# Will this change to a Trainium2 kernel pass its check?

The kernel runs 3 model parts in a row (beit, dsv2, gptneo) on the 8 cores of one Trainium2 chip. It is written with Tile and Bass and kept as a source tree under src/, which a build step joins into one file. The check builds it, runs it in the instruction-level simulator with the race detector on, and compares the outputs with a reference. The source before the change passes.

## The change

~~~diff
--- a/src/beit/attention.py
+++ b/src/beit/attention.py
@@ -18,17 +18,23 @@
         for n in tiles:
             q = slice(n // 2 * 128, n // 2 * 128 + 128)
             nc.tensor.matmul(arena.bank(SCORES[n % 4]), t.qT[own[n % 2], q], t.kT[own[n % 2], :], start=False, stop=True).then_inc(s.pe, 1)
-    def mix(_):
+    def mix(i):
+        q = slice(i * 128, (i + 1) * 128)
+        if i == 0:
+            nc.tensor.wait_ge(s.act, of_v[1])
         for r in range(4):
             for h in range(2):
-                mm = nc.tensor.matmul(arena.banks[4][own[h], :], t.v[:, r, own[h]], t.pt[:, h, r, :], start=r == 0, stop=r == 3)
+                mm = nc.tensor.matmul(arena.banks[4][own[h], q], t.v[:, r, own[h]], t.pt[:, h, r, q], start=r == 0, stop=r == 3)
         mm.then_inc(s.pe, 1)
-    def leave(_):
-        nc.scalar.activation(t.mixT[:], arena.bank(4), ACT.Identity, bias=c.cols_a[:, bv:bv + 1], scale=1.0).then_inc(s.act, 1)
+    def leave(i):
+        q = slice(i * 128, (i + 1) * 128)
+        nc.scalar.activation(t.mixT[:, q], arena.bank(4)[:, q], ACT.Identity, bias=c.cols_a[:, bv:bv + 1], scale=1.0).then_inc(s.act, 1)
+    of_v = []
     nc.tensor.wait_ge(s.dve, at[2] - 1)
     nc.tensor.wait_ge(s.act, at[1])
     at, left = attend(nc, arena, c, s, at, [512] * 8, SCORES, 2, scores, t.p, t.small[:, 8:40], (3, 7),
-                      lambda n: t.pt[:, n % 2, :, n // 2 * 128:n // 2 * 128 + 128], (0, 2, 4, 6), {0: (8, (6, 7))}, mix, leave,
-                      None, lambda n, pe, act: values(nc, arena, t, s, n, pe, act))
+                      lambda n: t.pt[:, n % 2, :, n // 2 * 128:n // 2 * 128 + 128], (0, 2, 4, 6),
+                      {0: (5, (0, 1)), 1: (6, (2, 3)), 2: (7, (4, 5)), 3: (8, (6, 7))}, mix, leave,
+                      (5, 6), lambda n, pe, act: values(nc, arena, t, s, n, pe, act, of_v))
     return at
 
--- a/src/beit/qkv.py
+++ b/src/beit/qkv.py
@@ -31,17 +31,21 @@
     nc.scalar.wait_ge(s.dve, dve + 1)
     nc.scalar.activation(t.kT[:], arena.bank(5), ACT.Identity, bias=c.cols_a[:, bk:bk + 1], scale=1.0).then_inc(s.act, 1)
     return pe + 4, act + 1, dve + 3, pool
-def values(nc, arena, t, s, r, pe, act):
+def values(nc, arena, t, s, r, pe, act, of_v):
     if r == 0:
         load = NUMBER["beit.wv"]
         nc.tensor.wait_ge(s.ring[load % RING], 16 * (load // RING + 1))
-    if r > 3:
+    if r == 4:
+        nc.scalar.wait_ge(s.pe, of_v[0])
+        nc.scalar.copy(t.v[:, :, :], arena.bank(5).rearrange("p (r e) -> p r e", r=4)).then_inc(s.act, 1)
+        of_v.append(act + 1)
+        return pe, act + 1
+    if r > 4:
         return pe, act
     mm = accumulate(nc, arena.bank(5)[:, r * 128:(r + 1) * 128], ((t.hT[:, k, r * 128:(r + 1) * 128], t.wv[:, k, :]) for k in range(8)))
     if r < 3:
         return pe, act
     mm.then_inc(s.pe, 1)
-    nc.scalar.wait_ge(s.pe, pe + 1)
-    nc.scalar.copy(t.v[:, :, :], arena.bank(5).rearrange("p (r e) -> p r e", r=4)).then_inc(s.act, 1)
-    return pe + 1, act + 1
+    of_v.append(pe + 1)
+    return pe + 1, act
 
--- a/src/beit/stages.py
+++ b/src/beit/stages.py
@@ -13,8 +13,13 @@
     nc.scalar.preload_act_table_set("natural_log_exp_and_others")
     done = {}
     with k.tc.tile_critical(name="loads_in", done=done):
+        consts.load_first(nc, c, s, k.ins)
         k.load(done, "beit.x0", "beit.hank1")
+        consts.load_columns(nc, c, s, k.ins)
         k.on_sp = nc.sync.partition_id()
+        nc.sync.nop().then_inc(s.sp, 1)
+        nc.scalar.nop().then_inc(s.act, 1)
+        done.update({(s.sp, 10): [c.rows_a[:], c.rows_b[:]], (s.act, 1): [c.first[:]]})
     with k.tc.tile_critical(name="pid_dve", done={(s.dve, 1): []}):
         k.on_dve = nc.vector.partition_id()
         nc.vector.nop().then_inc(s.dve, 1)
@@ -23,19 +28,18 @@
     with k.tc.tile_critical(name="own", done=done):
         out_proj.choose(nc, c, t, s, k.on_dve)
         done[(s.dve, 2)] = [t.sel[:], c.eye[:]]
-        k.pid = nc.gpsimd.partition_id()
-        nc.gpsimd.nop().then_inc(s.pool, 1)
-        done[(s.pool, 1)] = []
 def vectors(k):
     arena, c, s, t, done = k.arena, k.c, k.s, k.b, {}
     with k.tc.tile_critical(name="beit_vec", done=done):
         at = out_proj.vectors(k.nc, arena, c, t, s)
         settle(done, s, at, [t.lsa, t.lsr, t.bls, c.cols_a, c.ones, arena.banks[3]])
 def own_rows(k):
-    t, done = k.b, {}
+    nc, s, t, done = k.nc, k.s, k.b, {}
     with k.tc.tile_critical(name="beit_own", done=done):
-        out_proj.own_rows(k.nc, k.arena, t).then_inc(k.s.pe, 1)
-        done[(k.s.pe, 1)] = [t.sel[:], t.x[:], k.arena.banks[5][:]]
+        out_proj.own_rows(nc, k.arena, t).then_inc(s.pe, 1)
+        k.pid = nc.gpsimd.partition_id()
+        nc.gpsimd.nop().then_inc(s.pool, 1)
+        done.update({(s.pe, 1): [t.sel[:], t.x[:], k.arena.banks[5][:]], (s.pool, 1): []})
 def attention(k):
     nc, tc, arena, c, s, t = k.nc, k.tc, k.arena, k.c, k.s, k.b
     done = {}
@@ -45,8 +49,6 @@
         sp = stream.own(nc, s, done, dsv2_loads.own_tiles(k.d, k.ins, k.on_sp), k.d.wkvo, sp)
         k.load(done, "beit.wo", "dsv2.grow", sp)
         warm(nc, arena, c, 5, 12)
-        consts.load_first(nc, c, s, k.ins)
-        consts.load_columns(nc, c, s, k.ins)
         at = norm_in.run(nc, arena, c, t, s)
         done.update({(s.dve, at[2] + 1): [c.cols_a[:]], (s.dve, at[2] + 3): [c.cols_b[:]]})
         at = qkv.run(nc, arena, c, t, s, at)
@@ -64,7 +66,7 @@
         done = {}
         with tc.tile_critical(name="beit_out", done=done):
             nc.sync.wait_ge(s.pe, 1)
-            k.load(done, "beit.wdn", "dsv2.wg2")
+            k.load(done, "beit.wdn", "dsv2.lift")
             warm(nc, arena, c, 6, 8)
             at = out_proj.project(nc, arena, c, t, s)
             warm(nc, arena, c, 6, 8)
@@ -81,7 +83,7 @@
         done = {}
         with tc.tile_critical(name="beit_mlp", done=done):
             nc.sync.wait_ge(s.pe, 1)
-            k.load(done, "dsv2.wg0", "dsv2.wg0")
+            k.load(done, "dsv2.wg0", "gptneo.k1")
             warm(nc, arena, c, 6, 6)
             at = mlp.up(nc, arena, c, t, s)
             done[(s.pe, at[0])] = [t.wup[:], *[x[:] for x in mlp.landing(t)]]
--- a/src/common/consts.py
+++ b/src/common/consts.py
@@ -49,7 +49,7 @@
     for group, rows, sem in (("a", c.rows_a, s.cols_a), ("b", c.rows_b, s.cols_b)):
         at = 0
         for key, n in COLUMNS[group]:
-            nc.scalar.dma_start(rows[at:at + n, :], ins[key][:].rearrange("(k p) -> k p", p=P)).then_inc(sem, 16)
+            nc.sync.dma_start(rows[at:at + n, :], ins[key][:].rearrange("(k p) -> k p", p=P)).then_inc(sem, 16)
             at += n
 def load_first(nc, c, s, ins):
     for n, key in enumerate(("beit_g_a", "beit_b_a")):
--- a/src/common/order.py
+++ b/src/common/order.py
@@ -2,9 +2,9 @@
     "beit.x0", "beit.x1", "beit.x2", "beit.x3", "beit.wq", "beit.wk", "beit.wv", "beit.hank0", "beit.hank1",
     "dsv2.wqr", "beit.wo", "beit.wup",
     "beit.bor", "beit.lsr", "dsv2.cos", "dsv2.sin", "dsv2.grow",
-    "beit.wdn", "dsv2.lift", "dsv2.wg2",
-    "dsv2.wg0",
-    "gptneo.k0", "gptneo.k1", "dsv2.wo", "dsv2.wu0", "dsv2.wu2",
+    "beit.wdn", "dsv2.lift",
+    "dsv2.wg0", "dsv2.wo", "gptneo.k0", "gptneo.k1",
+    "dsv2.wu0", "dsv2.wg2", "dsv2.wu2",
     "dsv2.wg1", "dsv2.wu1", "dsv2.sg1", "dsv2.su1", "dsv2.wd0", "dsv2.wd1", "dsv2.wd2", "dsv2.wd3",
     "gptneo.wq", "gptneo.wk", "gptneo.wv", "gptneo.v0", "gptneo.v1", "gptneo.wo",
 )
--- a/src/common/softmax.py
+++ b/src/common/softmax.py
@@ -44,8 +44,8 @@
                 pe += form((n + 1) // group + ahead - 1)
             if fill is not None:
                 pe, act = fill(n, pe, act)
-            if idle is not None:
-                warm(nc, arena, c, idle, 1)
+            if idle is not None and n >= idle[1]:
+                warm(nc, arena, c, idle[0], 1)
         for h, ready in due:
             nc.scalar.wait_ge(s.pe, ready)
             leave(h)
@@ -71,6 +71,8 @@
             if n == last:
                 for i in tiles:
                     nc.tensor.wait_ge(*evac[i])
+                if h - 1 in left:
+                    nc.tensor.wait_ge(s.act, left[h - 1])
                 mix(h)
                 pe += 1
                 due.append((h, pe))
--- a/src/dsv2/stages.py
+++ b/src/dsv2/stages.py
@@ -14,8 +14,6 @@
     with tc.collective(replica_groups=EVERY, shared_outs=[x[:] for x in (t.lat, t.mix0, t.mix1)], sems=3) as cc:
         done = {}
         with tc.tile_critical(name="dsv2_entry", done=done):
-            nc.sync.wait_ge(s.pe, 3)
-            k.load(done, "gptneo.k0", "dsv2.wu2")
             warm(nc, arena, c, 4, 8)
             at = latents.norm(nc, arena, c, t, s)
             query.piece(nc, arena, t, 0)
@@ -32,6 +30,8 @@
         beit.rows(k)
         done = {}
         with tc.tile_critical(name="dsv2_mix", done=done):
+            nc.sync.wait_ge(s.pe, 1)
+            k.load(done, "dsv2.wu0", "dsv2.wu2")
             at = lift.run(nc, arena, c, t, s, k.on_dve)
             at, first = mix.run(nc, arena, c, t, s, at)
             done[(s.act, first)] = [t.mixs0[:]]
~~~

## Review

The diff changes beit/stages.py most: loads_in now carries the constant loads, and the ring loads move. Which critical blocks surround the moved loads, which semaphores do they wait on, and which done entries did they hold before the change?

~~~text
$ cat -n src/beit/stages.py | sed -n '1,80p'
1	from src.beit import attention as mix
2	from src.beit import finish, loads, mlp, norm_in, out_proj, qkv
3	from src.common import consts, stream
4	from src.common.exchange import EVERY, gather, scatter
5	from src.common.sems import settle
6	from src.common.warm import warm
7	from src.dsv2 import loads as dsv2_loads
8	from src.dsv2 import start as dsv2
9	def flat(x):
10	    return x[:].rearrange("p r k c -> p r (k c)")
11	def start(k):
12	    nc, c, s, t, d = k.nc, k.c, k.s, k.b, k.d
13	    nc.scalar.preload_act_table_set("natural_log_exp_and_others")
14	    done = {}
15	    with k.tc.tile_critical(name="loads_in", done=done):
16	        k.load(done, "beit.x0", "beit.hank1")
17	        k.on_sp = nc.sync.partition_id()
18	    with k.tc.tile_critical(name="pid_dve", done={(s.dve, 1): []}):
19	        k.on_dve = nc.vector.partition_id()
20	        nc.vector.nop().then_inc(s.dve, 1)
21	    consts.build(nc, c)
22	    done = {}
23	    with k.tc.tile_critical(name="own", done=done):
24	        out_proj.choose(nc, c, t, s, k.on_dve)
25	        done[(s.dve, 2)] = [t.sel[:], c.eye[:]]
26	        k.pid = nc.gpsimd.partition_id()
27	        nc.gpsimd.nop().then_inc(s.pool, 1)
28	        done[(s.pool, 1)] = []
29	def vectors(k):
30	    arena, c, s, t, done = k.arena, k.c, k.s, k.b, {}
31	    with k.tc.tile_critical(name="beit_vec", done=done):
32	        at = out_proj.vectors(k.nc, arena, c, t, s)
33	        settle(done, s, at, [t.lsa, t.lsr, t.bls, c.cols_a, c.ones, arena.banks[3]])
34	def own_rows(k):
35	    t, done = k.b, {}
36	    with k.tc.tile_critical(name="beit_own", done=done):
37	        out_proj.own_rows(k.nc, k.arena, t).then_inc(k.s.pe, 1)
38	        done[(k.s.pe, 1)] = [t.sel[:], t.x[:], k.arena.banks[5][:]]
39	def attention(k):
40	    nc, tc, arena, c, s, t = k.nc, k.tc, k.arena, k.c, k.s, k.b
41	    done = {}
42	    with tc.tile_critical(name="beit_in", done=done):
43	        nc.sync.wait_ge(s.pe, 1)
44	        sp = k.load(done, "dsv2.wqr", "dsv2.wqr")
45	        sp = stream.own(nc, s, done, dsv2_loads.own_tiles(k.d, k.ins, k.on_sp), k.d.wkvo, sp)
46	        k.load(done, "beit.wo", "dsv2.grow", sp)
47	        warm(nc, arena, c, 5, 12)
48	        consts.load_first(nc, c, s, k.ins)
49	        consts.load_columns(nc, c, s, k.ins)
50	        at = norm_in.run(nc, arena, c, t, s)
51	        done.update({(s.dve, at[2] + 1): [c.cols_a[:]], (s.dve, at[2] + 3): [c.cols_b[:]]})
52	        at = qkv.run(nc, arena, c, t, s, at)
53	        at = mix.run(nc, arena, c, t, s, at)
54	        settle(done, s, at, [t.x, t.h, t.hT, t.stats, t.aggr, t.small, t.wq, t.wk, t.wv, t.qT, t.kT, t.v, t.p, t.pt, t.mixT, t.hank,
55	                             t.gb, c.eye, c.flip, c.ones, c.first, c.rows_a, c.rows_b, c.eps6, *arena.banks])
56	def feed_forward(k):
57	    nc, tc, arena, c, s, t = k.nc, k.tc, k.arena, k.c, k.s, k.b
58	    land = [t.mixr, *mlp.landing(t), t.yall0, t.yall1, t.yall2, t.yall3, k.d.hT, k.d.rall, k.d.wkv]
59	    with tc.collective(replica_groups=EVERY, shared_outs=[x[:] for x in land], sems=15) as cc:
60	        scatter(cc, 0, t.mixr[:], t.mixT[:], "R p (S c) -> S p R c")
61	        own_rows(k)
62	        vectors(k)
63	        dsv2.fold_query(k)
64	        done = {}
65	        with tc.tile_critical(name="beit_out", done=done):
66	            nc.sync.wait_ge(s.pe, 1)
67	            k.load(done, "beit.wdn", "dsv2.wg2")
68	            warm(nc, arena, c, 6, 8)
69	            at = out_proj.project(nc, arena, c, t, s)
70	            warm(nc, arena, c, 6, 8)
71	            at = out_proj.norm(nc, arena, c, t, s, at)
72	            done.update({(s.act, at[1] - 1): [t.hs0[:]], (s.dve, at[2] - 1): [t.hs1[:]], (s.act, at[1]): [t.hs2[:]], (s.dve, at[2]): [t.hs3[:]]})
73	            at = out_proj.turn_residual(nc, arena, c, t, s, at)
74	            settle(done, s, at, [t.mixr, t.wo, t.lsa, t.bor, t.x1, t.stats, t.aggr, t.small, t.hn, t.x1bT, t.bls, c.eye, c.eye32, c.halves, c.ones,
75	                                 c.cols_a, c.eps6, *[arena.banks[i] for i in (0, 2, 3, 4, 5, 6, 7)]])
76	        for p, (dst, src) in enumerate(zip(mlp.landing(t), (t.hs0, t.hs1, t.hs2, t.hs3))):
77	            gather(cc, (1, 2, 13, 14)[p], flat(dst), src[:].rearrange("p k c -> p (k c)"), hold=p == 3)
78	        dsv2.tables(k)
79	        dsv2.fold_own(k)
80	        gather(cc, 12, k.d.wkv[:], k.d.wkvs[:])
~~~

The loads_in block holds only the ring load and a partition_id before the change; beit_in held load_first and load_columns, and beit_in waits on s.pe 1 on the sync queue first. Taken from k.load and s.sp in the diff: where do s.sp, RING, k.load, NUMBER, ORDER and the ring semaphores get set and waited on?

~~~text
$ grep -rnE 's\.sp\b|RING|def load|ORDER|\.ring\b|\.load\(|s\.cols_|s\.first|stream\.' src
src/gptneo/attention.py:3:from src.common.sems import RING
src/gptneo/attention.py:29:        nc.tensor.wait_ge(s.ring[load % RING], 16 * (load // RING + 1))
src/gptneo/weights.py:3:from src.common.sems import RING
src/gptneo/weights.py:7:    nc.tensor.wait_ge(s.ring[load % RING], 16 * (load // RING + 1))
src/gptneo/out_proj.py:5:from src.common.sems import RING
src/gptneo/out_proj.py:12:    nc.tensor.wait_ge(s.ring[load % RING], 16 * (load // RING + 1))
src/gptneo/loads.py:3:def loads(t, ins):
src/gptneo/qkv.py:4:from src.common.sems import RING
src/gptneo/qkv.py:10:    nc.tensor.wait_ge(s.ring[load % RING], 16 * (load // RING + 1))
src/schedule.py:23:    def load(self, done, first, last, at=0):
src/schedule.py:24:        return stream.issue(self.nc, self.s, self.loads, done, first, last, at)
src/common/stream.py:1:from src.common.order import NUMBER, ORDER
src/common/stream.py:2:from src.common.sems import RING
src/common/stream.py:6:        dst, src, tensor = loads[ORDER[n]]
src/common/stream.py:7:        if n >= RING:
src/common/stream.py:8:            nc.sync.wait_ge(s.ring[n % RING], 16 * (n // RING))
src/common/stream.py:9:        nc.sync.dma_start(dst, src).then_inc(s.ring[n % RING], 16)
src/common/stream.py:10:        nc.sync.nop().then_inc(s.sp, 1)
src/common/stream.py:11:        done[(s.sp, at + i + 1)] = [tensor[:]]
src/common/stream.py:16:    nc.sync.nop().then_inc(s.sp, 1)
src/common/stream.py:17:    done[(s.sp, at + 1)] = [tensor[:]]
src/common/order.py:1:ORDER = (
src/common/order.py:11:NUMBER = {name: n for n, name in enumerate(ORDER)}
src/common/consts.py:48:def load_columns(nc, c, s, ins):
src/common/consts.py:49:    for group, rows, sem in (("a", c.rows_a, s.cols_a), ("b", c.rows_b, s.cols_b)):
src/common/consts.py:54:def load_first(nc, c, s, ins):
src/common/consts.py:56:        nc.scalar.dma_start(c.first[:, n, :], ins[key][:].rearrange("(p k) -> p k", k=8)).then_inc(s.first, 16)
src/common/consts.py:59:    rows, sem = (c.rows_a, s.cols_a) if group == "a" else (c.rows_b, s.cols_b)
src/common/sems.py:1:RING = 24
src/common/sems.py:8:        self.ring = [tc.alloc_semaphore(f"ring{i}") for i in range(RING)]
src/beit/stages.py:16:        k.load(done, "beit.x0", "beit.hank1")
src/beit/stages.py:44:        sp = k.load(done, "dsv2.wqr", "dsv2.wqr")
src/beit/stages.py:45:        sp = stream.own(nc, s, done, dsv2_loads.own_tiles(k.d, k.ins, k.on_sp), k.d.wkvo, sp)
src/beit/stages.py:46:        k.load(done, "beit.wo", "dsv2.grow", sp)
src/beit/stages.py:67:            k.load(done, "beit.wdn", "dsv2.wg2")
src/beit/stages.py:84:            k.load(done, "dsv2.wg0", "dsv2.wg0")
src/beit/norm_in.py:4:from src.common.sems import RING
src/beit/norm_in.py:12:    nc.vector.wait_ge(s.ring[load % RING], 16 * (load // RING + 1))
src/beit/norm_in.py:35:    nc.vector.wait_ge(s.first, 32)
src/beit/mlp.py:5:from src.common.sems import RING
(66 lines in all)
~~~

The ring issue lives in src/common/stream.py lines 6 to 11, RING is 24, and nine loads from beit.x0 to beit.hank1 put the new nop at s.sp 10. The diff also alters the softmax driver: what does attend do with idle, fill, leave and the new left wait, and in which order per step?

~~~text
$ cat -n src/common/softmax.py | sed -n '1,80p'
1	from concourse import mybir
2	from src.common.pe import turn
3	from src.common.warm import warm
4	ALU = mybir.AluOpType
5	ACT = mybir.ActivationFunctionType
6	AX = mybir.AxisListType
7	def attend(nc, arena, c, s, at, widths, ring, group, scores, p, m, turned, dst, on_act, after, mix, leave, idle=None, fill=None):
8	    pe, act, dve, pool = at
9	    count, ahead = len(widths), len(ring) // group
10	    of_scores, of_exp, evac, left, due = {}, {}, {}, {}, []
11	    def form(g):
12	        tiles = range(g * group, min((g + 1) * group, count))
13	        scores(tiles)
14	        for i, n in enumerate(tiles):
15	            of_scores[n] = pe + i + 1
16	        return len(tiles)
17	    for g in range(ahead):
18	        pe += form(g)
19	    for n in range(-1, count + 1):
20	        if n + 1 < count:
21	            sb, pn, k = arena.bank(ring[(n + 1) % len(ring)], widths[n + 1]), p[:, (n + 1) % 3, 0:widths[n + 1]], 4 * n + 4
22	            nc.vector.wait_ge(s.pe, of_scores[n + 1])
23	            nc.vector.tensor_reduce(m[:, k:k + 1], sb, AX.X, ALU.max, negate=True).then_inc(s.dve, 1)
24	            dve += 1
25	            nc.scalar.wait_ge(s.dve, dve)
26	            nc.scalar.activation(pn, sb, ACT.Exp, bias=m[:, k:k + 1], scale=1.0, accum_out=m[:, k + 1:k + 2]).then_inc(s.act, 1)
27	            act += 1
28	            of_exp[n + 1] = act
29	        if 0 <= n < count:
30	            pn, k, w = p[:, n % 3, 0:widths[n]], 4 * n, widths[n]
31	            nc.vector.wait_ge(s.act, of_exp[n])
32	            nc.vector.reciprocal(m[:, k + 2:k + 3], m[:, k + 1:k + 2]).then_inc(s.dve, 1)
33	            nc.vector.wait_ge(s.dve, dve + 1)
34	            nc.vector.tensor_scalar(pn, pn, m[:, k + 2:k + 3], None, ALU.mult).then_inc(s.dve, 1)
35	            dve += 2
36	            nc.tensor.wait_ge(s.dve, dve)
37	            if n >= 2:
38	                nc.tensor.wait_ge(*evac[n - 2])
39	            tp = arena.bank16(turned[n % 2])
40	            turn(nc, tp, (pn[:, r * 128:(r + 1) * 128] for r in range(w // 128)), c.eye).then_inc(s.pe, 1)
41	            pe += 1
42	            of_turn = pe
43	            if (n + 1) % group == 0 and n + 1 + (ahead - 1) * group < count:
44	                pe += form((n + 1) // group + ahead - 1)
45	            if fill is not None:
46	                pe, act = fill(n, pe, act)
47	            if idle is not None:
48	                warm(nc, arena, c, idle, 1)
49	        for h, ready in due:
50	            nc.scalar.wait_ge(s.pe, ready)
51	            leave(h)
52	            act += 1
53	            left[h] = act
54	        due = []
55	        if n >= 1:
56	            w = widths[n - 1]
57	            src = arena.bank16(turned[(n - 1) % 2])[:, 0:w].rearrange("p (r t) -> p r t", t=128)
58	            if n - 1 in on_act:
59	                nc.scalar.wait_ge(s.pe, before_turn)
60	                nc.scalar.copy(dst(n - 1), src).then_inc(s.act, 1)
61	                act += 1
62	                evac[n - 1] = (s.act, act)
63	            else:
64	                nc.vector.wait_ge(s.pe, before_turn)
65	                nc.vector.tensor_copy(dst(n - 1), src).then_inc(s.dve, 1)
66	                dve += 1
67	                evac[n - 1] = (s.dve, dve)
68	        if n >= 0:
69	            before_turn = of_turn
70	        for h, (last, tiles) in after.items():
71	            if n == last:
72	                for i in tiles:
73	                    nc.tensor.wait_ge(*evac[i])
74	                mix(h)
75	                pe += 1
76	                due.append((h, pe))
77	    for h, ready in due:
78	        nc.scalar.wait_ge(s.pe, ready)
79	        leave(h)
80	        act += 1
~~~

The diff rewrites mix and leave in src/beit/attention.py and calls attend there. Taken from that hunk: which banks do the scores, the transposes and the mix use?

~~~text
$ cat -n src/beit/attention.py | sed -n '1,40p'
1	from concourse import mybir
2	from src.beit.qkv import values
3	from src.common.consts import first_column
4	from src.common.order import NUMBER
5	from src.common.sems import RING
6	from src.common.softmax import attend
7	ACT = mybir.ActivationFunctionType
8	SCORES = (0, 1, 2, 6)
9	def run(nc, arena, c, t, s, at):
10	    bv = first_column("beit_b_v")
11	    own = (slice(0, 64), slice(64, 128))
12	    for n in (NUMBER["beit.hank0"], NUMBER["beit.hank1"]):
13	        nc.tensor.wait_ge(s.ring[n % RING], 16 * (n // RING + 1))
14	    def scores(tiles):
15	        for n in tiles:
16	            lo = 384 - 128 * (n // 2)
17	            nc.tensor.matmul(arena.bank(SCORES[n % 4]), c.flip[:], t.hank[:, n % 2, lo:lo + 512], start=True, stop=False)
18	        for n in tiles:
19	            q = slice(n // 2 * 128, n // 2 * 128 + 128)
20	            nc.tensor.matmul(arena.bank(SCORES[n % 4]), t.qT[own[n % 2], q], t.kT[own[n % 2], :], start=False, stop=True).then_inc(s.pe, 1)
21	    def mix(_):
22	        for r in range(4):
23	            for h in range(2):
24	                mm = nc.tensor.matmul(arena.banks[4][own[h], :], t.v[:, r, own[h]], t.pt[:, h, r, :], start=r == 0, stop=r == 3)
25	        mm.then_inc(s.pe, 1)
26	    def leave(_):
27	        nc.scalar.activation(t.mixT[:], arena.bank(4), ACT.Identity, bias=c.cols_a[:, bv:bv + 1], scale=1.0).then_inc(s.act, 1)
28	    nc.tensor.wait_ge(s.dve, at[2] - 1)
29	    nc.tensor.wait_ge(s.act, at[1])
30	    at, left = attend(nc, arena, c, s, at, [512] * 8, SCORES, 2, scores, t.p, t.small[:, 8:40], (3, 7),
31	                      lambda n: t.pt[:, n % 2, :, n // 2 * 128:n // 2 * 128 + 128], (0, 2, 4, 6), {0: (8, (6, 7))}, mix, leave,
32	                      None, lambda n, pe, act: values(nc, arena, t, s, n, pe, act))
33	    return at
~~~

Softmax lines 19 to 76 set left in step h+6, before mix of the next tile, for every tile but the last, and bank 4 is the mix bank; hazards now open are bank 4 or 5 reuse, c.first and rows writes moved before consts.build, and an integer idle elsewhere. Does consts.build touch those tiles?

~~~text
$ cat -n src/common/consts.py | sed -n '1,75p'
1	from concourse import mybir
2	from src.common.arena import BF16, F32, P
3	ALU = mybir.AluOpType
4	MASKED = -(2.0 ** 100)
5	TABLE = {
6	    "const.eye": ("const", 0, [P, P], BF16),
7	    "const.flip": ("const", 256, [P, P], BF16),
8	    "const.ones": ("const", 512, [P, P], BF16),
9	    "const.mask": ("const", 768, [P, P], BF16),
10	    "const.eye32": ("const", 1024, [P, P], F32),
11	    "const.ones32": ("const", 1536, [P, P], F32),
12	    "const.halves": ("const", 10240, [P, P], F32),
13	    "const.rows_a": ("const", 2048, [P, P], BF16),
14	    "const.rows_b": ("const", 2304, [P, P], BF16),
15	    "const.cols_a": ("const", 2560, [P, 64], F32),
16	    "const.cols_b": ("const", 2816, [P, 64], F32),
17	    "const.first": ("const", 3136, [P, 2, 8], BF16),
18	    "const.eps6": ("const", 3072, [P, 1], F32),
19	    "const.eps5": ("const", 3104, [P, 1], F32),
20	}
21	COLUMNS = {
22	    "a": [("beit_b_q", 1), ("beit_b_k", 1), ("beit_b_v", 1), ("beit_g_m", 8),
23	          ("beit_b_m", 8), ("beit_b_up", 4), ("beit_b_down", 8), ("beit_ls_m", 8), ("gptneo_b_o", 16)],
24	    "b": [("dsv2_g_a", 16), ("dsv2_g_c", 4), ("dsv2_g_m", 2), ("gptneo_g_a", 16), ("gptneo_b_a", 16)],
25	}
26	def first_column(name):
27	    for group in COLUMNS.values():
28	        at = 0
29	        for key, n in group:
30	            if key == name:
31	                return at
32	            at += n
33	    raise KeyError(name)
34	def build(nc, c):
35	    g = nc.gpsimd
36	    g.memset(c.ones[:], 1.0)
37	    g.memset(c.ones32[:], 1.0)
38	    g.affine_select(c.eye[:], c.ones[:], [[-1, P]], ALU.is_equal, 0.0, base=0, channel_multiplier=1)
39	    g.affine_select(c.flip[:], c.ones[:], [[1, P]], ALU.is_equal, 0.0, base=1 - P, channel_multiplier=1)
40	    g.affine_select(c.eye32[:], c.ones32[:], [[-1, P]], ALU.is_equal, 0.0, base=0, channel_multiplier=1)
41	    g.memset(c.halves[:], 0.0)
42	    for at in (-64, 0, 64):
43	        g.affine_select(c.halves[:], c.halves[:], [[-1, P]], ALU.not_equal, 0.5, base=at, channel_multiplier=1)
44	    g.memset(c.eps6[:], 1e-6)
45	    g.memset(c.eps5[:], 1e-5)
46	    g.memset(c.mask[:], 0.0)
47	    g.affine_select(c.mask[:], c.mask[:], [[-1, P]], ALU.is_ge, MASKED, base=0, channel_multiplier=1)
48	def load_columns(nc, c, s, ins):
49	    for group, rows, sem in (("a", c.rows_a, s.cols_a), ("b", c.rows_b, s.cols_b)):
50	        at = 0
51	        for key, n in COLUMNS[group]:
52	            nc.scalar.dma_start(rows[at:at + n, :], ins[key][:].rearrange("(k p) -> k p", p=P)).then_inc(sem, 16)
53	            at += n
54	def load_first(nc, c, s, ins):
55	    for n, key in enumerate(("beit_g_a", "beit_b_a")):
56	        nc.scalar.dma_start(c.first[:, n, :], ins[key][:].rearrange("(p k) -> p k", k=8)).then_inc(s.first, 16)
57	def turn_columns(nc, arena, c, s, group, bank):
58	    n = sum(n for _, n in COLUMNS[group])
59	    rows, sem = (c.rows_a, s.cols_a) if group == "a" else (c.rows_b, s.cols_b)
60	    nc.tensor.wait_ge(sem, 16 * len(COLUMNS[group]))
61	    nc.tensor.transpose(arena.bank16(bank)[:, 0:n], rows[0:n, :], c.eye[0:n, 0:n]).then_inc(s.pe, 1)
62	def keep_columns(nc, arena, c, s, group, bank):
63	    n = sum(n for _, n in COLUMNS[group])
64	    cols = c.cols_a if group == "a" else c.cols_b
65	    nc.vector.tensor_copy(cols[:, 0:n], arena.bank16(bank)[:, 0:n]).then_inc(s.dve, 1)
~~~

Taken from the diff hunk that reads idle[1] in attend and the hunks that move k.pid and k.load: which calls of attend exist in src/, with which idle value, and where is k.pid used?

~~~text
$ grep -rnE 'attend\(|None, lambda|idle|\.pid\b|critical\(|\.wg0\b|\.wg2\b|dsv2\.wo|gptneo\.k[01]|partition_id' src
src/gptneo/stages.py:11:    with k.tc.tile_critical(name=f"gptneo_keys{h}", done=done):
src/gptneo/stages.py:16:    with k.tc.tile_critical(name="gptneo_qkv", done=done):
src/gptneo/stages.py:50:def attend(k):
src/gptneo/stages.py:52:    with k.tc.tile_critical(name="gptneo_mix", done=done):
src/gptneo/stages.py:67:    with k.tc.tile_critical(name="gptneo_out", done=done):
src/schedule.py:44:        gptneo.attend(k)
src/common/order.py:5:    "beit.wdn", "dsv2.lift", "dsv2.wg2",
src/common/order.py:6:    "dsv2.wg0",
src/common/order.py:7:    "gptneo.k0", "gptneo.k1", "dsv2.wo", "dsv2.wu0", "dsv2.wu2",
src/common/softmax.py:7:def attend(nc, arena, c, s, at, widths, ring, group, scores, p, m, turned, dst, on_act, after, mix, leave, idle=None, fill=None):
src/common/softmax.py:47:            if idle is not None:
src/common/softmax.py:48:                warm(nc, arena, c, idle, 1)
src/beit/stages.py:15:    with k.tc.tile_critical(name="loads_in", done=done):
src/beit/stages.py:17:        k.on_sp = nc.sync.partition_id()
src/beit/stages.py:18:    with k.tc.tile_critical(name="pid_dve", done={(s.dve, 1): []}):
src/beit/stages.py:19:        k.on_dve = nc.vector.partition_id()
src/beit/stages.py:23:    with k.tc.tile_critical(name="own", done=done):
src/beit/stages.py:26:        k.pid = nc.gpsimd.partition_id()
src/beit/stages.py:31:    with k.tc.tile_critical(name="beit_vec", done=done):
src/beit/stages.py:36:    with k.tc.tile_critical(name="beit_own", done=done):
src/beit/stages.py:42:    with tc.tile_critical(name="beit_in", done=done):
src/beit/stages.py:65:        with tc.tile_critical(name="beit_out", done=done):
src/beit/stages.py:67:            k.load(done, "beit.wdn", "dsv2.wg2")
src/beit/stages.py:82:        with tc.tile_critical(name="beit_mlp", done=done):
src/beit/stages.py:84:            k.load(done, "dsv2.wg0", "dsv2.wg0")
src/beit/stages.py:101:    with tc.tile_critical(name="beit_end", done=done):
src/beit/stages.py:110:    with k.tc.tile_critical(name="beit_rows", done=done):
src/beit/attention.py:30:    at, left = attend(nc, arena, c, s, at, [512] * 8, SCORES, 2, scores, t.p, t.small[:, 8:40], (3, 7),
src/beit/attention.py:32:                      None, lambda n, pe, act: values(nc, arena, t, s, n, pe, act))
src/dsv2/stages.py:16:        with tc.tile_critical(name="dsv2_entry", done=done):
src/dsv2/stages.py:18:            k.load(done, "gptneo.k0", "dsv2.wu2")
src/dsv2/stages.py:34:        with tc.tile_critical(name="dsv2_mix", done=done):
src/dsv2/stages.py:48:        with tc.tile_critical(name="dsv2_out", done=done):
src/dsv2/stages.py:59:    with tc.tile_critical(name="dsv2_x2rows", done=done):
src/dsv2/stages.py:63:    with tc.tile_critical(name="dsv2_up", done=done):
src/dsv2/stages.py:79:    with k.tc.tile_critical(name="dsv2_last", done=done):
src/dsv2/stages.py:81:        at = out_sums.last_tokens(nc, arena, t, s, k.pid)
src/dsv2/stages.py:87:    with k.tc.tile_critical(name=f"dsv2_rows{a}", done=done):
src/dsv2/stages.py:109:    with k.tc.tile_critical(name="dsv2_sum2", done=done):
src/dsv2/start.py:5:    with k.tc.tile_critical(name="dsv2_fold", done=done):
(46 lines in all)
~~~

The diff also splits values, which fills bank 5, from its copy. Taken from src/beit/qkv.py in the diff: which engine reads banks 4 and 5 before the first mix, and does the wait at lines 28 and 29 of src/beit/attention.py cover it?

~~~text
$ cat -n src/beit/qkv.py | sed -n '1,50p'
1	from concourse import mybir
2	from src.beit import config
3	from src.beit.norm_in import ON_ACT
4	from src.common.consts import first_column, keep_columns, turn_columns
5	from src.common.order import NUMBER
6	from src.common.pe import accumulate
7	from src.common.sems import RING
8	ALU = mybir.AluOpType
9	ACT = mybir.ActivationFunctionType
10	def run(nc, arena, c, t, s, at):
11	    pe, act, dve, pool = at
12	    bq, bk = first_column("beit_b_q"), first_column("beit_b_k")
13	    for n in (NUMBER["beit.wq"], NUMBER["beit.wk"]):
14	        nc.tensor.wait_ge(s.ring[n % RING], 16 * (n // RING + 1))
15	    for k in range(8):
16	        on_act = sum(j in ON_ACT for j in range(k + 1))
17	        nc.tensor.wait_ge(s.act, act - 4 + on_act)
18	        nc.tensor.wait_ge(s.dve, dve - 4 + k + 1 - on_act)
19	        for bank, w in ((4, t.wq), (5, t.wk)):
20	            mm = nc.tensor.matmul(arena.bank(bank), w[:, k, :], t.hT[:, k, :], start=k == 0, stop=k == 7)
21	            if k == 7:
22	                mm.then_inc(s.pe, 1)
23	    turn_columns(nc, arena, c, s, "a", 7)
24	    turn_columns(nc, arena, c, s, "b", 3)
25	    nc.vector.wait_ge(s.pe, pe + 3)
26	    keep_columns(nc, arena, c, s, "a", 7)
27	    nc.vector.wait_ge(s.dve, dve + 1)
28	    nc.vector.tensor_scalar(t.qT[:], arena.bank(4), c.cols_a[:, bq:bq + 1], config.SCALE, ALU.add, ALU.mult).then_inc(s.dve, 1)
29	    nc.vector.wait_ge(s.pe, pe + 4)
30	    keep_columns(nc, arena, c, s, "b", 3)
31	    nc.scalar.wait_ge(s.dve, dve + 1)
32	    nc.scalar.activation(t.kT[:], arena.bank(5), ACT.Identity, bias=c.cols_a[:, bk:bk + 1], scale=1.0).then_inc(s.act, 1)
33	    return pe + 4, act + 1, dve + 3, pool
34	def values(nc, arena, t, s, r, pe, act):
35	    if r == 0:
36	        load = NUMBER["beit.wv"]
37	        nc.tensor.wait_ge(s.ring[load % RING], 16 * (load // RING + 1))
38	    if r > 3:
39	        return pe, act
40	    mm = accumulate(nc, arena.bank(5)[:, r * 128:(r + 1) * 128], ((t.hT[:, k, r * 128:(r + 1) * 128], t.wv[:, k, :]) for k in range(8)))
41	    if r < 3:
42	        return pe, act
43	    mm.then_inc(s.pe, 1)
44	    nc.scalar.wait_ge(s.pe, pe + 1)
45	    nc.scalar.copy(t.v[:, :, :], arena.bank(5).rearrange("p (r e) -> p r e", r=4)).then_inc(s.act, 1)
46	    return pe + 1, act + 1
~~~

consts.build does not write rows_a, rows_b or first, and src/beit/qkv.py line 28 reads bank 4 before the waited count. From the moved ring loads in the diff: where does the dsv2 table place its tiles, and which share bytes with wo?

~~~text
$ grep -rnE '^ +"[a-z0-9]+\.[A-Za-z0-9_]+": \("(big|[a-bd-z][a-z0-9_]*)",' src/dsv2
src/dsv2/plan.py:3:    "dsv2.wqr": ("raw", 0, [128, 16, 384], BF16),
src/dsv2/plan.py:4:    "dsv2.wkv": ("raw", 12288, [128, 8, 576], BF16),
src/dsv2/plan.py:5:    "dsv2.wkvo": ("raw", 21504, [128, 2, 576], BF16),
src/dsv2/plan.py:6:    "dsv2.wkvs": ("raw", 23808, [128, 576], BF16),
src/dsv2/plan.py:7:    "dsv2.wqc": ("attn", 0, [128, 8, 512], BF16),
src/dsv2/plan.py:8:    "dsv2.lift": ("attn", 17408, [128, 4, 512], BF16),
src/dsv2/plan.py:9:    "dsv2.wo": ("attn", 21504, [128, 16, 256], BF16),
src/dsv2/plan.py:10:    "dsv2.wg": ("gate", 0, [128, 16, 880], BF16),
src/dsv2/plan.py:11:    "dsv2.wu": ("up", 0, [128, 16, 880], BF16),
src/dsv2/plan.py:12:    "dsv2.wd": ("down", 0, [128, 7, 2048], BF16),
src/dsv2/plan.py:13:    "dsv2.half": ("act", 2048, [128, 3, 384], F32),
src/dsv2/plan.py:14:    "dsv2.halfo": ("act", 2048, [128, 576], F32),
src/dsv2/plan.py:29:    "dsv2.hT": ("attn", 8192, [128, 4, 8, 2, 64], BF16),
src/dsv2/plan.py:30:    "dsv2.rall": ("act", 0, [1, 8, 64], F32),
src/dsv2/plan.py:31:    "dsv2.rq": ("act", 2048, [128, 384], F32),
src/dsv2/plan.py:32:    "dsv2.lat": ("early", 8192, [128, 8, 5, 64], BF16),
src/dsv2/plan.py:33:    "dsv2.mix0": ("early", 13312, [128, 8, 384], BF16),
src/dsv2/plan.py:34:    "dsv2.mix1": ("early", 19456, [128, 8, 384], BF16),
src/dsv2/plan.py:35:    "dsv2.resid": ("early", 25600, [128, 6, 2, 64], BF16),
src/dsv2/plan.py:36:    "dsv2.qn": ("early", 27648, [128, 2, 384], BF16),
src/dsv2/plan.py:37:    "dsv2.qr": ("early", 29184, [128, 2, 384], BF16),
src/dsv2/plan.py:38:    "dsv2.kn": ("early", 30720, [128, 2, 384], BF16),
src/dsv2/plan.py:39:    "dsv2.v": ("early", 32256, [128, 3, 256], BF16),
src/dsv2/plan.py:40:    "dsv2.pt": ("early", 33792, [128, 2, 3, 384], BF16),
src/dsv2/plan.py:41:    "dsv2.p": ("early", 38400, [128, 3, 384], BF16),
src/dsv2/plan.py:42:    "dsv2.latv": ("act", 2048, [128, 4, 384], BF16),
src/dsv2/plan.py:43:    "dsv2.mixs0": ("act", 5120, [128, 384], BF16),
src/dsv2/plan.py:44:    "dsv2.mixs1": ("act", 5888, [128, 384], BF16),
src/dsv2/plan.py:45:    "dsv2.x2T": ("raw", 24576, [128, 2, 384], F32),
src/dsv2/plan.py:46:    "dsv2.residg": ("act", 6656, [128, 2, 384], BF16),
src/dsv2/plan.py:47:    "dsv2.xgs0": ("early", 35328, [128, 192], BF16),
src/dsv2/plan.py:48:    "dsv2.xgs1": ("early", 35712, [128, 192], BF16),
src/dsv2/plan.py:49:    "dsv2.xgs2": ("early", 36096, [128, 384], BF16),
src/dsv2/plan.py:50:    "dsv2.sq": ("early", 36864, [128, 2, 384], BF16),
src/dsv2/plan.py:51:    "dsv2.ssrow": ("early", 38400, [1, 384], F32),
src/dsv2/plan.py:52:    "dsv2.x2n": ("act", 5376, [128, 3, 256], F32),
src/dsv2/plan.py:53:    "dsv2.xg0": ("early", 0, [128, 8, 384], BF16),
src/dsv2/plan.py:54:    "dsv2.xg1": ("early", 6144, [128, 8, 384], BF16),
src/dsv2/plan.py:55:    "dsv2.ssall": ("early", 40960, [8, 384], F32),
src/dsv2/plan.py:56:    "dsv2.rst": ("early", 27648, [128, 384], F32),
(59 lines in all)
~~~

dsv2/plan.py puts wo at attn 21504, 16 by 256 of BF16, so 8192 bytes to 29696, after lift at 17408 with 4096 bytes; the other names need region bases. From those region names: where does beit/ place its tiles, and what does its plan list in up?

~~~text
$ grep -rnE '^ +"[a-z0-9]+\.[A-Za-z0-9_]+": \(' src/beit
src/beit/plan.py:3:    "beit.wq": ("early", 0, [128, 8, 128], BF16),
src/beit/plan.py:4:    "beit.wk": ("early", 2048, [128, 8, 128], BF16),
src/beit/plan.py:5:    "beit.wv": ("early", 4096, [128, 8, 128], BF16),
src/beit/plan.py:6:    "beit.wo": ("early", 6144, [128, 8, 1024], BF16),
src/beit/plan.py:7:    "beit.wup": ("early", 22528, [128, 8, 512], BF16),
src/beit/plan.py:8:    "beit.wdn": ("early", 30720, [128, 4, 1024], BF16),
src/beit/plan.py:9:    "beit.hank": ("early", 38912, [128, 2, 896], BF16),
src/beit/plan.py:10:    "beit.x": ("down", 0, [128, 4, 1024], BF16),
src/beit/plan.py:11:    "beit.h": ("down", 8192, [128, 4, 1024], BF16),
src/beit/plan.py:12:    "beit.hT": ("down", 16384, [128, 8, 512], BF16),
src/beit/plan.py:13:    "beit.qT": ("down", 24576, [128, 512], BF16),
src/beit/plan.py:14:    "beit.kT": ("down", 25600, [128, 512], BF16),
src/beit/plan.py:15:    "beit.v": ("down", 26624, [128, 4, 128], BF16),
src/beit/plan.py:16:    "beit.mixT": ("down", 27648, [128, 512], BF16),
src/beit/plan.py:17:    "beit.pt": ("down", 8192, [128, 2, 4, 512], BF16),
src/beit/plan.py:18:    "beit.p": ("act", 2048, [128, 3, 512], BF16),
src/beit/plan.py:19:    "beit.x1": ("down", 16384, [128, 512], F32),
src/beit/plan.py:20:    "beit.hn": ("down", 18432, [128, 512], BF16),
src/beit/plan.py:21:    "beit.lsa": ("up", 1024, [128, 512], BF16),
src/beit/plan.py:22:    "beit.bor": ("up", 2048, [1, 1024], BF16),
src/beit/plan.py:23:    "beit.lsr": ("up", 4096, [1, 1024], BF16),
src/beit/plan.py:24:    "beit.hs0": ("act", 8192, [128, 2, 64], BF16),
src/beit/plan.py:25:    "beit.hs1": ("act", 8448, [128, 2, 64], BF16),
src/beit/plan.py:26:    "beit.hs2": ("act", 8704, [128, 2, 64], BF16),
src/beit/plan.py:27:    "beit.hs3": ("act", 8960, [128, 2, 64], BF16),
src/beit/plan.py:28:    "beit.x1bT": ("act", 9216, [128, 8, 64], F32),
src/beit/plan.py:29:    "beit.hall0": ("up", 10240, [128, 8, 2, 64], BF16),
src/beit/plan.py:30:    "beit.hall1": ("up", 12288, [128, 8, 2, 64], BF16),
src/beit/plan.py:31:    "beit.hall2": ("up", 14336, [128, 8, 2, 64], BF16),
src/beit/plan.py:32:    "beit.hall3": ("up", 16384, [128, 8, 2, 64], BF16),
src/beit/plan.py:33:    "beit.yall0": ("up", 18432, [128, 8, 2, 64], BF16),
src/beit/plan.py:34:    "beit.yall1": ("up", 20480, [128, 8, 2, 64], BF16),
src/beit/plan.py:35:    "beit.yall2": ("up", 22528, [128, 8, 2, 64], BF16),
src/beit/plan.py:36:    "beit.yall3": ("up", 24576, [128, 8, 2, 64], BF16),
src/beit/plan.py:37:    "beit.mixr": ("up", 26624, [128, 8, 64], BF16),
src/beit/plan.py:38:    "beit.ysrc0": ("down", 8192, [128, 8, 2, 64], BF16),
src/beit/plan.py:39:    "beit.ysrc1": ("down", 10240, [128, 8, 2, 64], BF16),
src/beit/plan.py:40:    "beit.ysrc2": ("down", 12288, [128, 8, 2, 64], BF16),
src/beit/plan.py:41:    "beit.ysrc3": ("down", 14336, [128, 8, 2, 64], BF16),
src/beit/plan.py:42:    "beit.hid": ("down", 24576, [128, 4, 512], BF16),
(56 lines in all)
~~~

The new code also depends on region bases and on gptneo.k0 and gptneo.k1, both issued in beit_mlp by the change. From the c.* tiles declared with src.common.arena in consts.py line 2: what bases and sizes do the regions have, and how are tiles opened?

~~~text
$ cat -n src/common/arena.py | sed -n '1,80p'
1	from concourse import mybir
2	BF16, F32 = mybir.dt.bfloat16, mybir.dt.float32
3	P = 128
4	BASE, END = 16640, 229344
5	REGIONS = {
6	    "const": (0, 10752),
7	    "gate": (10752, 28160),
8	    "up": (38912, 28160),
9	    "down": (67072, 28672),
10	    "attn": (95744, 29696),
11	    "raw": (125440, 30720),
12	    "early": (156160, 42496),
13	    "act": (198656, 13984),
14	}
15	assert all(a + n <= END - BASE for a, n in REGIONS.values())
16	class Arena:
17	    def __init__(self, nc):
18	        self.nc = nc
19	        slab = nc.alloc_sbuf_tensor("arena", [P, END - BASE - 64], mybir.dt.uint8)
20	        assert slab is not None
21	        self.banks = [nc.alloc_psum_tensor(f"bank{i}", [P, 512], F32) for i in range(8)]
22	    def place(self, name, region, at, shape, dtype=BF16):
23	        first, room = REGIONS[region]
24	        size = (2 if dtype == BF16 else 4)
25	        for n in shape[1:]:
26	            size *= n
27	        assert at % 32 == 0 and at + size <= room, f"{name}: {at} + {size} bytes in {region} of {room}"
28	        return self.nc.alloc_sbuf_tensor_at(name, list(shape), dtype, offset=BASE + first + at)
29	    def bank(self, i, cols=512, rows=P):
30	        return self.banks[i][0:rows, 0:cols]
31	    def bank16(self, i):
32	        return self.banks[i][:, :].bitcast(BF16)
33	class Names:
34	    def __init__(self, arena, table):
35	        for name, (region, at, shape, dtype) in table.items():
36	            setattr(self, name.split(".")[1], arena.place(name, region, at, shape, dtype))
~~~

Beit tables put hall and yall in up at 10240 to 26624, and the arena bases are printed; dsv2.wu covers up from 0, so its loads must wait. From gptneo.k0 and k1 in the new order: where do their tiles and the other gptneo tiles of the shared regions lie?

~~~text
$ grep -rnE '\("(raw|attn|gate|up|down|early|act)", [0-9]+|\.k[01]|f"gptneo|gptneo_keys|"gptneo\.k' src/gptneo
src/gptneo/stages.py:11:    with k.tc.tile_critical(name=f"gptneo_keys{h}", done=done):
src/gptneo/plan.py:3:    "gptneo.kp": ("raw", 0, [128, 2, 16, 128], BF16),
src/gptneo/plan.py:4:    "gptneo.vp": ("raw", 8192, [128, 2, 16, 128], BF16),
src/gptneo/plan.py:5:    "gptneo.wq": ("raw", 16384, [128, 16, 256], BF16),
src/gptneo/plan.py:6:    "gptneo.wk": ("attn", 0, [128, 16, 256], BF16),
src/gptneo/plan.py:7:    "gptneo.wv": ("attn", 8192, [128, 16, 256], BF16),
src/gptneo/plan.py:8:    "gptneo.wo": ("attn", 16384, [128, 2, 2048], BF16),
src/gptneo/plan.py:9:    "gptneo.oall": ("gate", 16384, [128, 8, 256], BF16),
src/gptneo/plan.py:10:    "gptneo.xT": ("up", 20480, [128, 16, 16], BF16),
src/gptneo/plan.py:11:    "gptneo.cen": ("up", 20992, [128, 16, 16], F32),
src/gptneo/plan.py:12:    "gptneo.sq": ("up", 22016, [128, 16, 16], BF16),
src/gptneo/plan.py:13:    "gptneo.hg": ("up", 23040, [128, 16, 17], BF16),
src/gptneo/plan.py:14:    "gptneo.rst": ("up", 23584, [128, 16], F32),
src/gptneo/plan.py:15:    "gptneo.qf": ("up", 23808, [128, 32], F32),
src/gptneo/plan.py:16:    "gptneo.qb": ("up", 23936, [128, 32], BF16),
src/gptneo/plan.py:17:    "gptneo.vn": ("up", 24000, [128, 32], F32),
src/gptneo/plan.py:18:    "gptneo.prod": ("up", 24128, [128, 32], F32),
src/gptneo/plan.py:19:    "gptneo.sT": ("up", 24256, [128, 32], F32),
src/gptneo/plan.py:20:    "gptneo.pT": ("up", 24384, [128, 32], BF16),
src/gptneo/plan.py:21:    "gptneo.mix": ("up", 24448, [128, 32], BF16),
src/gptneo/plan.py:22:    "gptneo.small": ("up", 24512, [32, 16], F32),
src/gptneo/plan.py:23:    "gptneo.diag": ("up", 24576, [32, 32], F32),
src/gptneo/plan.py:24:    "gptneo.p": ("up", 24704, [32, 128], BF16),
src/gptneo/plan.py:25:    "gptneo.os": ("up", 24960, [128, 16, 16], BF16),
src/gptneo/plan.py:26:    "gptneo.xb": ("up", 25472, [128, 16, 16], F32),
src/gptneo/plan.py:27:    "gptneo.o": ("up", 26496, [128, 2, 128], BF16),
src/gptneo/plan.py:28:    "gptneo.pe": ("up", 27008, [32, 129], F32),
src/gptneo/plan.py:29:    "gptneo.kn": ("up", 27552, [128, 32], F32),
src/gptneo/weights.py:6:    load = NUMBER[f"gptneo.k{h}"]
src/gptneo/loads.py:7:            out[f"gptneo.{name}{h}"] = (w[:, h, :, :], ins[key][:, h, :, :].rearrange("b s e -> s b e"), w)
~~~

From the dsv2_entry hunk, which drops the sync wait on s.pe 3: which tiles do that block and dsv2_mix settle, and do they overlap the loads now issued in beit_mlp?

~~~text
$ cat -n src/dsv2/stages.py | sed -n '1,60p'
1	from contextlib import contextmanager
2	from src.beit import stages as beit
3	from src.beit.finish import row_tiles as beit_rows
4	from src.common.counts import Counts, finish
5	from src.common.exchange import EVERY, credit, gather, hold, scatter
6	from src.common.sems import settle
7	from src.common.warm import warm
8	from src.dsv2 import attention as mix
9	from src.dsv2.config import HALVES
10	from src.dsv2 import down as out_sums, experts as hidden, finish as total, latents, lift, out_proj, query
11	from src.gptneo import stages as gptneo
12	def attention(k):
13	    nc, tc, arena, c, s, t = k.nc, k.tc, k.arena, k.c, k.s, k.d
14	    with tc.collective(replica_groups=EVERY, shared_outs=[x[:] for x in (t.lat, t.mix0, t.mix1)], sems=3) as cc:
15	        done = {}
16	        with tc.tile_critical(name="dsv2_entry", done=done):
17	            nc.sync.wait_ge(s.pe, 3)
18	            k.load(done, "gptneo.k0", "dsv2.wu2")
19	            warm(nc, arena, c, 4, 8)
20	            at = latents.norm(nc, arena, c, t, s)
21	            query.piece(nc, arena, t, 0)
22	            query.piece(nc, arena, t, 1)
23	            at = latents.turn(nc, arena, c, t, s, at)
24	            done[(s.dve, at[2])] = [t.lsrc[:], arena.banks[0][:], arena.banks[5][:]]
25	            query.piece(nc, arena, t, 2)
26	            at = query.roots(nc, arena, c, t, s, at)
27	            done[(s.dve, at[2])] = [arena.banks[3][:]]
28	            at = query.last_piece(nc, arena, t, s, at)
29	            settle(done, s, at, [t.wqc, t.latn, t.ktmp, t.krot, t.kcs, t.small, t.hT, t.rall, t.rq, t.qn, t.qr, t.qtab,
30	                                 c.eye, c.ones, c.ones32, c.cols_b, c.eps6, *[arena.banks[i] for i in (1, 2, 4, 7)]])
31	        gather(cc, 2, beit.flat(t.lat), t.lsrc[:].rearrange("p k c -> p (k c)"))
32	        beit.rows(k)
33	        done = {}
34	        with tc.tile_critical(name="dsv2_mix", done=done):
35	            at = lift.run(nc, arena, c, t, s, k.on_dve)
36	            at, first = mix.run(nc, arena, c, t, s, at)
37	            done[(s.act, first)] = [t.mixs0[:]]
38	            settle(done, s, at, [t.lat, t.latv, t.lift, t.kn, t.v, t.qn, t.qr, t.p, t.pt, t.small, t.mixs1, t.hT, t.resid, t.residg,
39	                                 c.eye, c.mask, c.cols_b, *arena.banks])
40	        for h, (dst, src) in enumerate(((t.mix0, t.mixs0), (t.mix1, t.mixs1))):
41	            gather(cc, h, dst[:], src[:])
42	        for h in range(2):
43	            gptneo.keys(k, h)
44	def experts(k):
45	    nc, tc, arena, c, s, t = k.nc, k.tc, k.arena, k.c, k.s, k.d
46	    with tc.collective(replica_groups=EVERY, shared_outs=[x[:] for x in (t.xg0, t.xg1, t.ssall)], sems=4) as cc:
47	        done = {}
48	        with tc.tile_critical(name="dsv2_out", done=done):
49	            warm(nc, arena, c, 3, 3)
50	            at = out_proj.run(nc, arena, c, t, s)
51	            done.update({(s.dve, 1): [t.xgs0[:]], (s.dve, 2): [t.xgs1[:]], (s.dve, 5): [t.xgs2[:]], (s.dve, 7): [t.x2T[:]]})
52	            settle(done, s, at, [t.wo, t.mix0, t.mix1, t.resid, t.residg, t.sq, t.ssrow, c.ones, c.eye, c.cols_b,
53	                                 *[arena.banks[i] for i in (0, 1, 2, 3, 4)]])
54	        for i, tokens in enumerate(HALVES):
55	            gather(cc, i, t.xg0[:, :, tokens], (t.xgs0, t.xgs1)[i][:])
56	        gather(cc, 2, t.xg1[:], t.xgs2[:])
57	        gather(cc, 3, t.ssall[:], t.ssrow[:], "R p c -> S (R p) c")
58	    done = {}
59	    with tc.tile_critical(name="dsv2_x2rows", done=done):
60	        at = total.residual_rows(nc, arena, c, t, s)
~~~

The gptneo listing put gptneo.kp at raw 0 to 8192, inside dsv2.wqr at raw 0 to 12288; dsv2_entry settles wqc and not wqr, but the reader of wqr is not shown. Left open: the release of wqr, the handling of s.act and s.pool between blocks, and the sync order in dsv2_mix.

## Verdict

1. The change splits the BEiT mix and its leave by query tile, delays the copy of v, warms bank 5, and moves the column loads, the Pool id read and several ring loads.
2. Before, one mix at step 8 and the immediate v copy ordered banks 4 and 5. Now mix(0) at step 5 waits for evac 0 and 1 and for of_v[1], the copy emitted at step 4; warm writes bank 5 from step 6, behind that wait on the tensor engine. mix(h) waits for left[h-1], which softmax.py line 53 sets in step 5+h, before mix(h) is emitted. The last forms are at step 3, and the counts follow emission order.
3. Bank 4's earlier reader, qkv.py line 28, is covered by the wait on at[2] - 1, bank 5's by at[1].
4. Nine ring loads and one nop make s.sp 10. consts.build writes neither rows nor first.
5. The ring users shown take their waits from NUMBER, and wg2 becomes load 24, which waits on ring 0.
6. wo, at attn 21504 to 29696, follows lift at 17408 plus 4096 and misses hT at 8192 to 16384. wu now starts later.
7. The weightiest risk is kp over wqr, loaded in beit_mlp. dsv2_entry settles wqc, so fold_query before beit_out likely ends wqr. This stays open, as does the handling of s.act and s.pool across blocks; both likely hold.

Forecast: passes.

## The check

~~~text
tile_stack_beit_dsv2_gptneo.py: 47 modules, 1772 lines
Relative error of output 0 in the simulator: 3.510e-03
Relative error of output 1 in the simulator: 5.937e-03
Relative error of output 2 in the simulator: 6.653e-03
1 passed
~~~

## What the pass rests on

The check passed with relative errors of 3.510e-03, 5.937e-03 and 6.653e-03, which agrees with the verdict but does not show why. This patch takes away the wait on of_v[1] in mix, lines that the diff printed. Does any other wait order the scalar copy into t.v before the first mix reads it?

The wait on s.act at of_v[1] orders the scalar copy of bank 5 into t.v, emitted in step 4 behind exp(5), before mix(0) of step 5 reads t.v on the tensor engine. Without it, step 5 gives the tensor engine the turn wait on vector work that followed exp(5), the waits on evac 3 and evac 0 and 1, all fulfilled by work that does not stand behind the copy. exp(6) does stand behind it, but its wait comes only in step 6. The kernel should fail with a data race on t.v.

~~~diff
--- a/src/beit/attention.py
+++ b/src/beit/attention.py
@@ -20,8 +20,6 @@
             nc.tensor.matmul(arena.bank(SCORES[n % 4]), t.qT[own[n % 2], q], t.kT[own[n % 2], :], start=False, stop=True).then_inc(s.pe, 1)
     def mix(i):
         q = slice(i * 128, (i + 1) * 128)
-        if i == 0:
-            nc.tensor.wait_ge(s.act, of_v[1])
         for r in range(4):
             for h in range(2):
                 mm = nc.tensor.matmul(arena.banks[4][own[h], q], t.v[:, r, own[h]], t.pt[:, h, r, q], start=r == 0, stop=r == 3)
~~~

The build should succeed and the race detector should stop the run with a RaceCondition between the scalar copy that writes v and the first tensor matmul of mix(0) that reads v.

~~~text
tile_stack_beit_dsv2_gptneo.py: 47 modules, 1770 lines
E   concourse.bass_interp.WorkerRaceCondition: Worker process crashed during simulation: 1 (exit code 1), 2 (exit code 1), 3 (exit code 1), 4 (exit code 1), 5 (exit code 1), 6 (exit code 1), 7 (exit code 1), 8 (exit code 1)
E   Worker 1 raised bass_rust.RaceCondition: Single-core race (core 0)
E   READ(timed_kernel/beit.v_120) without proper synchronization with prior op WRITE(timed_kernel/beit.v_120) which is Activation instruction #24, but this READ is only synchronized with Activation instructions through #23.
E   Prior Instruction I-671 : ACT TensorCopy wait:S[pe]>=21 out=[dt.bfloat16@timed_kernel/beit.v_120_set:[[512, 128], [1, 512]]] in=[dt.float32@bank5_set:[[512, 128], [1, 512]]]  update:S[act]++1 layer=timed_kernel
E   Current Instruction I-692 :  PE Matmult wait:S[dve]>=34 out=[dt.float32@bank4_set:[[512, 64], [1, 128]]] in=[dt.bfloat16@timed_kernel/beit.pt_122_set:[[4096, 128], [1, 128]], dt.bfloat16@timed_kernel/beit.v_120_set:[[512, 128], [1, 64]]] start_tensor_calc=True stop_tensor_calc=False tile_size=(128, 64) tile_position=(0, 0)  layer=timed_kernel
E   Prior WRITE AP: PhysicalAccessPattern(ap=[[512, 128], [1, 512]], offset=0, dtype=dt.bfloat16, dynamic_ap_info=None, memref='timed_kernel/beit.v_120', memsetref='timed_kernel/beit.v_120_set', shape_register=None, bass_ap=None)
E   Current READ AP: PhysicalAccessPattern(ap=[[512, 128], [1, 64]], offset=0, dtype=dt.bfloat16, dynamic_ap_info=None, memref='timed_kernel/beit.v_120', memsetref='timed_kernel/beit.v_120_set', shape_register=None, bass_ap=None)
E   Shadow view of prior WRITE:325
E   Shadow view of current READ:327
E   Prior Instruction Traceback:
E     File "test_sim_stack_beit_dsv2_gptneo.py", line 1161, in test_tile_stack_beit_dsv2_gptneo
E       _rtest()
E     File "test_sim_stack_beit_dsv2_gptneo.py", line 867, in test_tile_stack_beit_dsv2_gptneo
E       _ret = tile_stack_beit_dsv2_gptneo_kernel(tc, ins, outs)
E     File "src/main.py:6, in tile_stack_beit_dsv2_gptneo_kernel
E       schedule__run(tc, ins, outs)
E     File "src/schedule.py:30, in schedule__run
E       beit_stages__attention(k)
E     File "src/beit/stages.py:55, in beit_stages__attention
E       at = beit_attention__run(nc, arena, c, t, s, at)
E     File "src/beit/attention.py:33, in beit_attention__run
E       at, left = common_softmax__attend(nc, arena, c, s, at, [512] * 8, beit_attention__SCORES, 2, scores, t.p, t.small[:, 8:40], (3, 7),
E     File "src/common/softmax.py:46, in common_softmax__attend
E       pe, act = fill(n, pe, act)
E     File "src/beit/attention.py:36, in <lambda>
E       (5, 6), lambda n, pe, act: beit_qkv__values(nc, arena, t, s, n, pe, act, of_v))
E     File "src/beit/qkv.py:40, in beit_qkv__values
E       nc.scalar.copy(t.v[:, :, :], arena.bank(5).rearrange("p (r e) -> p r e", r=4)).then_inc(s.act, 1)
E   Current Instruction Traceback:
E     File "test_sim_stack_beit_dsv2_gptneo.py", line 1161, in test_tile_stack_beit_dsv2_gptneo
E       _rtest()
E     File "test_sim_stack_beit_dsv2_gptneo.py", line 867, in test_tile_stack_beit_dsv2_gptneo
E       _ret = tile_stack_beit_dsv2_gptneo_kernel(tc, ins, outs)
E     File "src/main.py:6, in tile_stack_beit_dsv2_gptneo_kernel
E       schedule__run(tc, ins, outs)
E     File "src/schedule.py:30, in schedule__run
E       beit_stages__attention(k)
E     File "src/beit/stages.py:55, in beit_stages__attention
E       at = beit_attention__run(nc, arena, c, t, s, at)
E     File "src/beit/attention.py:33, in beit_attention__run
...
E     File "src/beit/attention.py:25, in mix
E       mm = nc.tensor.matmul(arena.banks[4][own[h], q], t.v[:, r, own[h]], t.pt[:, h, r, q], start=r == 0, stop=r == 3)
E   caused by RuntimeError: in instruction I-692: OpDebugInfo(OpDebugInfoData { op_name: None, tensorizer_id: None, filename: Some("tile_stack_beit_dsv2_gptneo.py"), lineno: Some(385), bass_funcname: Some("beit_attention__run.<locals>.mix"), kernel_name: Some("test_tile_stack_beit_dsv2_gptneo:timed_kernel"), 
E   (The other workers' errors are in this exception's `raised`, and on stderr.)
1 failed
~~~

## Why

In the changed kernel, values in src/beit/qkv.py issues the scalar copy of bank 5 into beit.v in step 4, and mix(0) in src/beit/attention.py reads beit.v in step 5, after the tensor engine has waited for s.act to reach of_v[1]. With that wait alone removed, the run ended in a RaceCondition: the copy was Activation instruction #24, and the matmul was synchronized with Activation through #23. With it, the check passed. The runs do not isolate the wait on left[h - 1], the moved column loads or the new ring order.

In the source before the change and in the version that passed, the tensor engine waited, before its first read of beit.v, for an s.act count no lower than the copy's own; the run without such a wait failed.

Read before the verdict: src/beit/stages.py:1-80, src/common/softmax.py:1-80, src/beit/attention.py:1-40, src/common/consts.py:1-75, src/beit/qkv.py:1-50, src/common/arena.py:1-80, src/dsv2/stages.py:1-60.
